# Will this change to a Trainium2 kernel pass its check?

The kernel runs 3 model parts in a row (fnetl, yuan, dsdec) on the 8 cores of one Trainium2 chip. It is written with Tile and Bass and kept as a source tree under src/, which a build step joins into one file. The check builds it, runs it in the instruction-level simulator with the race detector on, and compares the outputs with a reference. The source before the change passes.

## The change

~~~diff
--- a/src/common/kit.py
+++ b/src/common/kit.py
@@ -10,7 +10,7 @@
         self.evacs = 0
     def warm(self, us, bank=7):
         ps = self.ps.take(bank)
-        for _ in range(int(us / 0.22)):
+        for _ in range(int(us / 0.3)):
             self.nc.tensor.matmul(ps[:, :], self.ident[:], self.sb["zeros"][:], start=True, stop=True)
     def evac(self, out, in_, scale=None):
         self.evacs += 1
--- a/src/common/thin_mlp.py
+++ b/src/common/thin_mlp.py
@@ -4,7 +4,7 @@
     return [(b, min(P, half - b)) for b in range(0, half, P)]
 def gate_up(k, shared, w, half, bank):
     ps = k.ps.take(bank)
-    thin.project(k, ps, shared, lambda kt: [w[:, kt, g // 2, (g % 2) * half : (g % 2 + 1) * half] for g in range(GROUPS)])
+    thin.project(k, ps, shared, lambda kt: [w(kt)[:, g // 2, (g % 2) * half : (g % 2 + 1) * half] for g in range(GROUPS)])
     return ps
 def hidden(k, ps, half, rstd, s, hid):
     low, high = slice(0, 64), slice(64, P)
--- a/src/dsdec/config.py
+++ b/src/dsdec/config.py
@@ -10,6 +10,7 @@
 EPS = 1e-6
 SCALE = 0.072168784
 HALF = 342
+EARLY = 4
 PAD = 32
 SHARDS = {
     "dsdec_w_q": (None, SPLIT),
--- a/src/dsdec/finish.py
+++ b/src/dsdec/finish.py
@@ -1,6 +1,6 @@
 from src.common import thin, thin_mlp
 from src.common.types import ALU, GROUPS, P
-from src.dsdec.config import ALL_HEADS, CC, EPS, FIRST, HALF, HEADS, SEQS
+from src.dsdec.config import ALL_HEADS, CC, EARLY, EPS, FIRST, HALF, HEADS, SEQS
 from src.yuan.config import BULK
 def mixed(k, banks):
     nc, drow, cT, mixT = k.nc, k.sb["d.drow"], k.sb["d.cT"], k.sb["d.mixT"]
@@ -27,10 +27,13 @@
     x2, x = k.sb["d.x2"], k.sb["y.y1T"][:, :, BULK:]
     k.nc.vector.tensor_tensor(x2[:], thin.own_sum(k, banks[0]), x, op=ALU.add)
     thin.share(k, x2[:], k.cols["dsdec_g_m own"], ("d.xg", "d.sqt", "d.row"), banks[1])
+def weights(k):
+    first, rest = k.sb["d.wgu0"], k.sb["d.wgu1"]
+    return lambda kt: first[:, kt] if kt < EARLY else rest[:, kt - EARLY]
 def gate_up(k, banks):
     sb = k.sb
     rstd = thin.rstd(k, sb["d.small"], banks[1], EPS)
-    ps = thin_mlp.gate_up(k, sb["land.rows"], sb["d.wgu"], HALF, banks[0])
+    ps = thin_mlp.gate_up(k, sb["land.rows"], weights(k), HALF, banks[0])
     thin_mlp.hidden(k, ps, HALF, rstd, sb["d.s"], sb["d.hid"])
 def down(k, banks):
     sb = k.sb
--- a/src/dsdec/plan.py
+++ b/src/dsdec/plan.py
@@ -2,7 +2,7 @@
 from src.common.steps import STEP
 from src.common.stream import Load, down_parts, gate_up_parts, pieces, tiles
 from src.common.types import BF16, CORES, F32, P
-from src.dsdec.config import CC, HALF, HEADS, KV, LAT, PAD, ROT, ROW, S, SEQS, SI
+from src.dsdec.config import CC, EARLY, HALF, HEADS, KV, LAT, PAD, ROT, ROW, S, SEQS, SI
 BLOCKS = 3
 ROWS = SEQS * PAD
 def bufs():
@@ -25,7 +25,8 @@
         b("uv", (P, CC, HEADS * P), BF16, "sum", "mix"),
         b("turner", (P, P), BF16, "norm1", "query"),
         b("wo", (P, HEADS, 2048), BF16, "query", "mix"),
-        b("wgu", (P, 16, 2, 2 * HALF), BF16, "mix", "end"),
+        b("wgu0", (P, EARLY, 2, 2 * HALF), BF16, "query", "end"),
+        b("wgu1", (P, 16 - EARLY, 2, 2 * HALF), BF16, "mix", "end"),
         b("wd", (P, 2, BLOCKS, 2048), BF16, "mix", "end"),
         b("gc", (SEQS, LAT), BF16, "start", "attend"),
         b("cs", (SEQS, 2, 32), BF16, "start", "attend"),
@@ -81,8 +82,12 @@
     load("wkv", whole("w_kv"), "sum")
     load("uv", heads("w_uv"), "sum")
     cache(2, "query")
-    load("wo", whole("w_o"), "query")
-    load("wgu", lambda t, ins: gate_up_parts(t, ins["dsdec_w_gate"], ins["dsdec_w_up"]), "mix")
+    for half, step in enumerate(("query", "mix")):
+        rows = slice(half * EARLY * P, (EARLY, 16)[half] * P)
+        gate_up = lambda t, ins, rows=rows: gate_up_parts(t, ins["dsdec_w_gate"][rows, :], ins["dsdec_w_up"][rows, :])
+        load(f"wgu{half}", gate_up, step)
+        if half == 0:
+            load("wo", whole("w_o"), step)
     load("wd", lambda t, ins: down_parts(t, ins["dsdec_w_down"], HALF), "mix")
     return out
 
--- a/src/fnetl/mlp.py
+++ b/src/fnetl/mlp.py
@@ -17,8 +17,8 @@
             nc.scalar.activation(out, in_, ACT.Gelu_apprx_tanh, bias=bias)
         yield 1.1
 def down(k, par, banks, send=True):
-    nc, hT, w = k.nc, k.sb["f.hT." + par], k.sb["f.wdn"]
-    part = k.sb["f.part." + par]
+    nc, hT, w, part = k.nc, k.sb["f.hT." + par], k.sb["f.wdn"], k.sb["f.part." + par]
+    held = []
     for j, (first, n) in enumerate(TILES):
         rows = 8 * n
         for h in range(2):
@@ -26,10 +26,18 @@
             for m in range(HK):
                 lhsT = hT[:, m, 8 * first : 8 * first + rows]
                 nc.tensor.matmul(ps[:rows, :], lhsT, w[:, m, h * 512 : (h + 1) * 512], start=m == 0, stop=m == HK - 1)
-            k.evac(part[:rows, j, h * 512 : (h + 1) * 512], ps[:rows, :])
-        if send:
-            scatter(k, par, j)
+            held.append((part[:rows, j, h * 512 : (h + 1) * 512], ps[:rows, :]))
         yield 1.8
+        if j or send:
+            yield from copied(k, par, held, j if send else None)
+    yield from copied(k, par, held, None)
+def copied(k, par, held, tile):
+    if held:
+        while held:
+            k.evac(*held.pop(0))
+        if tile is not None:
+            scatter(k, par, tile)
+        yield 0.01
 def scatter(k, par, j):
     rows = 8 * TILES[j][1]
     part, recv = k.sb["f.part." + par], k.sb["f.recv." + par]
--- a/src/schedule.py
+++ b/src/schedule.py
@@ -1,4 +1,3 @@
-import itertools
 from concourse import bass
 from src.common import exchange, order, setup, vectors
 from src.common.kit import Kit
@@ -33,56 +32,55 @@
     dft.own_rows(k)
     vectors.load_own(k)
     dft.positions(k)
+    vectors.columns(k)
+    vectors.run(k)
 def fnet(k):
     norm1.run(k, dft.features(k))
     k.stream.pump(STEP["norm1"])
-    vectors.columns(k)
     norm1.fold(k, 2)
-    vectors.run(k)
     norm1.residual(k)
     prepare.masks(k)
     prepare.swap(k)
     cache.pads(k)
     cache.rotation(k)
     k.warm(3)
-    fold = prepare.fold(k)
-    order.together(mlp.up(k, "odd", (0, 1, 2, 3)), itertools.islice(fold, 4))
-    order.together(mlp.down(k, "odd", (0, 1, 2, 3)), itertools.islice(fold, 3))
-    order.run(fold)
-    k.stream.pump(STEP["norm2"])
+    order.run(mlp.up(k, "odd", (0, 1, 2, 3)))
+    order.run(mlp.down(k, "odd", (0, 1, 2, 3)))
     order.run(mlp.up(k, "even", FILL))
     norm2.run(k, "odd", norm2.sums(k, "odd", (0, 1)))
     k.filler.add("down.even", mlp.down(k, "even", FILL, send=False))
     k.filler.fill(3.5)
     handover.send(k, (2, 3))
+    order.run(prepare.fold(k))
     k.filler.finish("down.even")
     prepare.tables(k, 0)
-    k.warm(4)
+    k.warm(3)
 def yuan(k):
     qkv.run(k)
     for j in range(3):
         mlp.scatter(k, "even", j)
-    k.stream.pump(STEP["att"])
+    k.stream.pump(STEP["qkv"])
     attend.last_scores(k, 0)
     scored = attend.bulk_scores(k, (4, 5))
     attend.last_mix(k, (1, 2))
     thin_path.project(k, 3)
+    k.stream.pump(STEP["att"])
     order.run(attend.bulk_softmax(k, scored))
     k.nc.scalar.preload_act_table(ACT.Silu)
     k.warm(3)
     k.stream.pump(STEP["o"])
     order.run(attend.bulk_mix(k, scored, (6, 7, 4, 5)))
-    k.filler.add("norm2.even", norm2.even(k, (6, 7)))
     k.filler.add("o.bulk", bulk_o.project(k, FILL))
+    k.filler.fill(1.5)
     thin_path.attended(k, (0, 1))
     k.filler.finish("o.bulk")
+    order.run(norm2.even(k, (6, 7)))
+    order.run(cache.turn_up_keys(k, FILL))
     thin_path.gate_up(k, (2, 3))
-    order.run(cache.turn_up_keys(k, FILL))
     k.stream.pump(STEP["mlp"])
     order.run(cache.turn_cache(k, 0, FILL))
     thin_path.down(k, (0, 1))
-    k.filler.add("sum.bulk", bulk_o.attended(k, (4, 5, 6)))
-    k.filler.finish("sum.bulk")
+    order.run(bulk_o.attended(k, (4, 5, 6)))
     thin_path.finish(k, (2, 3))
 def dsdec(k):
     k.stream.pump(STEP["sum"])
@@ -90,32 +88,32 @@
     query.run(k, (0, 1, 2, 3))
     k.stream.pump(STEP["query"])
     order.run(bulk_mlp.token_norms(k, (4, 5)))
+    k.filler.add("gate_up", bulk_mlp.gate_up(k, FILL))
     order.run(cache.turn_cache(k, 2, FILL))
-    k.filler.add("gate_up", bulk_mlp.gate_up(k, FILL))
-    k.filler.fill(2)
     newtoken.run(k, 3)
     dsdec_attend.queries(k, 0)
+    k.filler.fill(2)
     scored = dsdec_attend.scores(k, 1)
     total = dsdec_attend.soften(k, *scored)
-    k.filler.fill(3)
+    k.filler.fill(2)
     dsdec_attend.flip(k, (0, 3))
     dsdec_attend.mix(k, total, 1)
     k.stream.pump(STEP["mix"])
-    k.filler.fill(3)
+    k.filler.fill(6)
     finish.mixed(k, (0, 2, 3))
     finish.project(k, 1)
-    norm2.store(k, "odd")
-    k.filler.fill(4)
+    k.filler.fill(6)
     finish.attended(k, (0, 2))
-    k.filler.fill(5)
+    k.filler.fill(6)
     finish.gate_up(k, (0, 1))
     k.filler.fill(2)
     finish.down(k, (2, 3))
-    norm2.output(k)
-    k.filler.fill(4)
-    finish.output(k, (0, 1))
     k.filler.finish("gate_up")
     k.filler.add("down", bulk_mlp.down(k, FILL))
+    k.filler.fill(2)
+    norm2.store(k, "odd")
+    finish.output(k, (0, 1))
+    norm2.output(k)
     k.filler.finish("down")
     order.run(bulk_mlp.output(k, (4, 5, 6, 7)))
 
--- a/src/yuan/plan.py
+++ b/src/yuan/plan.py
@@ -9,8 +9,8 @@
         return Buf("y." + name, shape, dtype, STEP[born], STEP[dies], landing, on)
     return [
         b("w3", (P, DK, 3, 256), BF16, "norm1", "qkv"),
-        b("whigh", (P, DK, 3, 256), BF16, "norm1", "down"),
-        b("tmp", (P, 2, 768), F32, "up", "down"),
+        b("whigh", (P, DK, 3, 256), BF16, "norm1", "over"),
+        b("tmp", (P, 2, 2, 768), F32, "down", "over"),
         b("cs", (P, 3, 2, P), BF16, "norm1", "over"),
         b("csT", (P, 2, T), F32, "over", "qkv"),
         b("swap", (P, P), BF16, "norm1", "qkv"),
@@ -30,7 +30,7 @@
         b("mixT", (P, HEADS, T), BF16, "att", "mlp"),
         b("wo", (P, HEADS, 2048), BF16, "norm1", "mlp"),
         b("wgu", (P, 2 * DK, 2, 2 * HALF), BF16, "norm1", "end"),
-        b("wd", (P, 2, BLOCKS, 2048), BF16, "norm2", "end"),
+        b("wd", (P, 2, BLOCKS, 2048), BF16, "qkv", "end"),
         b("small", (P, 2), F32, "mlp", "mlp"),
         b("part", (P, 512), BF16, "att", "sum"),
         b("x2", (P, 2, 32), F32, "o", "query"),
@@ -75,6 +75,6 @@
     load("cs", rotary)
     load("wo", lambda t, ins: pieces(t[:], tiles(ins["yuan_w_o"][:, :])))
     load("wgu", lambda t, ins: gate_up_parts(t, ins["yuan_w_gate"], ins["yuan_w_up"]))
-    load("wd", lambda t, ins: down_parts(t, ins["yuan_w_down"], HALF), "norm2")
+    load("wd", lambda t, ins: down_parts(t, ins["yuan_w_down"], HALF), "qkv")
     return out
 
--- a/src/yuan/prepare.py
+++ b/src/yuan/prepare.py
@@ -3,9 +3,10 @@
 def fold(k):
     nc, w3, high, tmp, gain = k.nc, k.sb["y.w3"], k.sb["y.whigh"], k.sb["y.tmp"], k.cols["yuan_g_a"]
     for d in range(DK):
-        low, part = flat(w3[:, d]), tmp[:, d % 2, :]
-        nc.scalar.mul(part, low, gain[:, d : d + 1])
-        nc.vector.scalar_tensor_tensor(low, flat(high[:, d]), gain[:, DK + d : DK + d + 1], part, op0=ALU.mult, op1=ALU.add)
+        low, up = tmp[:, d % 2, 0, :], tmp[:, d % 2, 1, :]
+        nc.scalar.mul(low, flat(w3[:, d]), gain[:, d : d + 1])
+        nc.scalar.mul(up, flat(high[:, d]), gain[:, DK + d : DK + d + 1])
+        nc.gpsimd.tensor_tensor(flat(w3[:, d]), low, up, op=ALU.add)
         yield 0
 def flat(ap):
     return ap.rearrange("p m n -> p (m n)")
--- a/src/yuan/thin_path.py
+++ b/src/yuan/thin_path.py
@@ -17,7 +17,7 @@
 def gate_up(k, banks):
     sb = k.sb
     rstd = thin.rstd(k, sb["y.small"], banks[1], EPS)
-    ps = thin_mlp.gate_up(k, sb["land.rows"], sb["y.wgu"], HALF, banks[0])
+    ps = thin_mlp.gate_up(k, sb["land.rows"], lambda kt: sb["y.wgu"][:, kt], HALF, banks[0])
     thin_mlp.hidden(k, ps, HALF, rstd, sb["y.s"], sb["y.hid"])
 def down(k, banks):
     sb = k.sb
~~~

## Review

The change moves fold in fnet, moves pumps, splits dsdec wgu, defers evacuations in fnetl down, and resizes lifetimes. First question: what order of calls does src/schedule.py hold before the change?

~~~text
$ cat -n src/schedule.py | sed -n '1,80p'
1	import itertools
2	from concourse import bass
3	from src.common import exchange, order, setup, vectors
4	from src.common.kit import Kit
5	from src.common.steps import STEP
6	from src.common.types import ACT
7	from src.dsdec import attend as dsdec_attend
8	from src.dsdec import cache, finish, newtoken, query
9	from src.dsdec import plan as dsdec_plan
10	from src.fnetl import dft, handover, mlp, norm1, norm2
11	from src.fnetl import plan as fnetl_plan
12	from src.yuan import attend, bulk_mlp, bulk_o, prepare, qkv, thin_path
13	from src.yuan import plan as yuan_plan
14	FILL = (4, 5, 6, 7)
15	def run(tc, ins, outs):
16	    bufs = setup.bufs() + vectors.bufs() + fnetl_plan.bufs() + yuan_plan.bufs() + dsdec_plan.bufs()
17	    loads = fnetl_plan.loads() + yuan_plan.loads() + dsdec_plan.loads()
18	    with tc.sbuf_pool(name="arena", bufs=1) as sbuf, tc.psum_pool(name="banks", bufs=1) as psum:
19	        k = Kit(tc, ins, outs, sbuf, psum, bufs, loads)
20	        k.bass, k.filler = bass, order.Filler()
21	        k.out_landings = {**norm2.landings(k.nc), **bulk_mlp.landings(k.nc)}
22	        landings = k.sb.landings() + [t[:, :, :] for t in k.out_landings.values()]
23	        dft.pads(k)
24	        k.stream.pump(STEP["start"])
25	        with exchange.opened(tc, landings) as k.ex, tc.manual_schedule():
26	            begin(k)
27	            fnet(k)
28	            yuan(k)
29	            dsdec(k)
30	def begin(k):
31	    setup.run(k)
32	    dft.tables(k)
33	    dft.own_rows(k)
34	    vectors.load_own(k)
35	    dft.positions(k)
36	def fnet(k):
37	    norm1.run(k, dft.features(k))
38	    k.stream.pump(STEP["norm1"])
39	    vectors.columns(k)
40	    norm1.fold(k, 2)
41	    vectors.run(k)
42	    norm1.residual(k)
43	    prepare.masks(k)
44	    prepare.swap(k)
45	    cache.pads(k)
46	    cache.rotation(k)
47	    k.warm(3)
48	    fold = prepare.fold(k)
49	    order.together(mlp.up(k, "odd", (0, 1, 2, 3)), itertools.islice(fold, 4))
50	    order.together(mlp.down(k, "odd", (0, 1, 2, 3)), itertools.islice(fold, 3))
51	    order.run(fold)
52	    k.stream.pump(STEP["norm2"])
53	    order.run(mlp.up(k, "even", FILL))
54	    norm2.run(k, "odd", norm2.sums(k, "odd", (0, 1)))
55	    k.filler.add("down.even", mlp.down(k, "even", FILL, send=False))
56	    k.filler.fill(3.5)
57	    handover.send(k, (2, 3))
58	    k.filler.finish("down.even")
59	    prepare.tables(k, 0)
60	    k.warm(4)
61	def yuan(k):
62	    qkv.run(k)
63	    for j in range(3):
64	        mlp.scatter(k, "even", j)
65	    k.stream.pump(STEP["att"])
66	    attend.last_scores(k, 0)
67	    scored = attend.bulk_scores(k, (4, 5))
68	    attend.last_mix(k, (1, 2))
69	    thin_path.project(k, 3)
70	    order.run(attend.bulk_softmax(k, scored))
71	    k.nc.scalar.preload_act_table(ACT.Silu)
72	    k.warm(3)
73	    k.stream.pump(STEP["o"])
74	    order.run(attend.bulk_mix(k, scored, (6, 7, 4, 5)))
75	    k.filler.add("norm2.even", norm2.even(k, (6, 7)))
76	    k.filler.add("o.bulk", bulk_o.project(k, FILL))
77	    thin_path.attended(k, (0, 1))
78	    k.filler.finish("o.bulk")
79	    thin_path.gate_up(k, (2, 3))
80	    order.run(cache.turn_up_keys(k, FILL))
~~~

Lines 36 to 79 hold the old order: prepare.fold runs beside mlp.up and mlp.down odd, and vectors.columns follows norm1.run. The plan of yuan changes three buffers. Which lifetimes do the yuan buffers have?

~~~text
$ cat -n src/yuan/plan.py | sed -n '1,79p'
1	from src.common.arena import Buf
2	from src.common.steps import STEP
3	from src.common.stream import Load, down_parts, gate_up_parts, pieces, tiles
4	from src.common.types import BF16, CORES, F32, P
5	from src.yuan.config import BULK, DK, HALF, HEADS, SLOT, T, TILES
6	BLOCKS = 3
7	def bufs():
8	    def b(name, shape, dtype, born, dies, landing=False, on=""):
9	        return Buf("y." + name, shape, dtype, STEP[born], STEP[dies], landing, on)
10	    return [
11	        b("w3", (P, DK, 3, 256), BF16, "norm1", "qkv"),
12	        b("whigh", (P, DK, 3, 256), BF16, "norm1", "down"),
13	        b("tmp", (P, 2, 768), F32, "up", "down"),
14	        b("cs", (P, 3, 2, P), BF16, "norm1", "over"),
15	        b("csT", (P, 2, T), F32, "over", "qkv"),
16	        b("swap", (P, P), BF16, "norm1", "qkv"),
17	        b("rope", (P, 3, T), F32, "qkv", "o"),
18	        b("plain", (P, 2, T), BF16, "qkv", "qkv"),
19	        b("turned", (P, 2, 2, T), F32, "qkv", "qkv"),
20	        b("in", (P, CORES, SLOT // 2), F32, "start", "o", True),
21	        b("vin", (P, DK, T), BF16, "qkv", "qkv"),
22	        b("qT", (P, HEADS, T), BF16, "qkv", "o"),
23	        b("kT", (P, HEADS, T), BF16, "qkv", "o"),
24	        b("v", (P, 3, HEADS * P), BF16, "qkv", "o"),
25	        b("mask", (P, P + 64), BF16, "norm1", "o"),
26	        b("p", (P, 2, T), F32, "att", "o"),
27	        b("pn", (P, 5, T), BF16, "att", "o"),
28	        b("pT", (P, 2, 4 * P), BF16, "att", "o"),
29	        b("stat", (P, 16), F32, "att", "o"),
30	        b("mixT", (P, HEADS, T), BF16, "att", "mlp"),
31	        b("wo", (P, HEADS, 2048), BF16, "norm1", "mlp"),
32	        b("wgu", (P, 2 * DK, 2, 2 * HALF), BF16, "norm1", "end"),
33	        b("wd", (P, 2, BLOCKS, 2048), BF16, "norm2", "end"),
34	        b("small", (P, 2), F32, "mlp", "mlp"),
35	        b("part", (P, 512), BF16, "att", "sum"),
36	        b("x2", (P, 2, 32), F32, "o", "query"),
37	        b("xg", (P, 2, 32), BF16, "o", "query"),
38	        b("sqt", (P, 2, 32), BF16, "o", "query"),
39	        b("row", (1, 32), F32, "o", "query"),
40	        b("s", (P, HALF), BF16, "mlp", "mlp"),
41	        b("hid", (P, HALF), BF16, "mlp", "mlp"),
42	        b("hidT", (P, BLOCKS, 64), BF16, "mlp", "sum"),
43	        b("resT", (P, 2, T), BF16, "qkv", "sum"),
44	        b("partb", (P, 16, BULK), BF16, "o", "sum"),
45	        b("partd", (P, 16, BULK), BF16, "end", "end"),
46	        b("recvb", (P, CORES, 2, BULK), BF16, "start", "sum", on="land.bulk1"),
47	        b("x2T", (P, 2, BULK), F32, "sum", "end"),
48	        b("x2g", (P, 2, BULK), BF16, "sum", "query"),
49	        b("sq", (P, 2, BULK), BF16, "sum", "sum"),
50	        b("ssrow", (1, BULK), F32, "sum", "query"),
51	        b("ss", (CORES, BULK), F32, "start", "attend", True),
52	        b("xall", (P, CORES, 2, BULK), BF16, "start", "end", on="land.bulk0"),
53	        b("tok", (P, 4), F32, "attend", "attend"),
54	        b("diag", (P, 3, P), F32, "attend", "attend"),
55	        b("r2", (P, BULK), F32, "attend", "end"),
56	        b("gs", (P, 2, 2, BULK), BF16, "attend", "end"),
57	        b("hb", (P, 2 * BLOCKS, BULK), BF16, "attend", "end"),
58	        b("recvd", (P, CORES, 2, BULK), BF16, "start", "end", on="land.bulk1"),
59	        b("y1T", (P, 2, T), BF16, "sum", "end"),
60	        b("rows", (P, 3, 256), BF16, "end", "end"),
61	    ]
62	def loads():
63	    out = []
64	    def load(buf, parts, step="norm1"):
65	        out.append(Load("y." + buf, parts, STEP[step]))
66	    def qkv(half):
67	        rows = slice(half * DK * P, (half + 1) * DK * P)
68	        return lambda t, ins: [(t[:, :, i, :], tiles(ins["yuan_" + n][rows, :])) for i, n in enumerate(("w_q", "w_k", "w_v"))]
69	    def rotary(t, ins):
70	        tables = [(i, ins["yuan_" + n]) for i, n in enumerate(("cos", "sin"))]
71	        full = [(t[:, :2, i, :64], table[: 2 * P, :].rearrange("(t p) f -> p t f", p=P)) for i, table in tables]
72	        return full + [(t[: T - 2 * P, 2, i, :64], table[2 * P :, :]) for i, table in tables]
73	    load("w3", qkv(0))
74	    load("whigh", qkv(1))
75	    load("cs", rotary)
76	    load("wo", lambda t, ins: pieces(t[:], tiles(ins["yuan_w_o"][:, :])))
77	    load("wgu", lambda t, ins: gate_up_parts(t, ins["yuan_w_gate"], ins["yuan_w_up"]))
78	    load("wd", lambda t, ins: down_parts(t, ins["yuan_w_down"], HALF), "norm2")
79	    return out
~~~

y.wd moves to qkv, y.whigh and y.tmp to over. Which lifetimes do the fnetl buffers have, which could now lie on the same bytes?

~~~text
$ cat -n src/fnetl/plan.py | sed -n '1,66p'
1	from src.common import vectors
2	from src.common.arena import Buf
3	from src.common.steps import STEP
4	from src.common.stream import Load, pieces, tiles
5	from src.common.types import BF16, F32, P
6	from src.fnetl.config import BASE, DK, HALF, HK, ROWS, T, TI, TILES, TOKENS
7	X1 = {"odd": ("land.bulk0", 0), "even": ("land.bulk0", 3072)}
8	X2 = {"odd": ("land.bulk1", 0), "even": ("land.bulk0", 0)}
9	def bufs():
10	    def b(name, shape, dtype, born, dies, on=("", 0)):
11	        return Buf("f." + name, shape, dtype, STEP[born], STEP[dies], on=on[0], at=on[1])
12	    out = [
13	        b("rows", (ROWS, 2, T), BF16, "start", "dft"),
14	        *(b(f"x{i}", (P, 1024), BF16, "start", "dft") for i in range(TI)),
15	        b("xres", (ROWS, 1024), BF16, "start", "norm1"),
16	        b("tT", (P, TI, 2 * ROWS), BF16, "start", "dft"),
17	        b("aT", (P, DK, 2 * ROWS), BF16, "dft", "dft"),
18	        *(b(f"{n}{i}", (P, 2, 1024), BF16, "start", "dft") for n in ("cosd", "sind") for i in range(DK // 2)),
19	        b("gain1", (ROWS, 1024), BF16, "start", "norm1"),
20	        b("affine2", (ROWS, 2, 1024), BF16, "start", "o"),
21	        b("bias", (ROWS, 1024), F32, "start", "norm1"),
22	        b("wup", (P, DK, 512), BF16, "start", "down"),
23	        b("wdn", (P, HK, 1024), BF16, "start", "norm2"),
24	        b("v", (ROWS, 1024), F32, "norm1", "norm1"),
25	        b("xhat", (ROWS, 1024), BF16, "norm1", "norm1"),
26	        b("res", (ROWS, 1024), F32, "norm1", "o"),
27	        b("src1", (P, 2, DK, HALF), BF16, "norm1", "down"),
28	        b("small", (P, 64), F32, "norm1", "o"),
29	        b("bup", (P, HK), F32, "dft", "down"),
30	        b("shift", (P, DK), BF16, "dft", "norm1"),
31	        b("v2", (ROWS, 1024), F32, "norm2", "o"),
32	        b("y", (ROWS, 1024), BF16, "norm2", "gate"),
33	        b("over", (P, 200), F32, "norm2", "over"),
34	        b("diag", (HALF, HALF), F32, "norm2", "over"),
35	    ]
36	    for par in BASE:
37	        out += [
38	            b("x1T." + par, (P, 8, DK, HALF), BF16, "start", "down", on=X1[par]),
39	            b("hT." + par, (P, HK, TOKENS), BF16, "up", "norm2"),
40	            b("part." + par, (P, len(TILES), 1024), BF16, "down", "att"),
41	            b("recv." + par, (P, len(TILES), 1024), BF16, "start", "over", on=X2[par]),
42	        ]
43	    return out
44	def rows_of(ap, parity):
45	    return ap.rearrange("(r two) d -> two r d", two=2)[parity]
46	def loads():
47	    out = []
48	    def load(buf, parts):
49	        out.append(Load("f." + buf, parts, STEP["start"]))
50	    def own_tables(t, ins):
51	        tables = enumerate((ins["fnetl_cos_t"], ins["fnetl_sin_t"]))
52	        return [
53	            (t[base : base + HALF, i, :], rows_of(table[:, :], 1 if par == "odd" else 0))
54	            for i, table in tables
55	            for par, base in BASE.items()
56	        ]
57	    load("rows", own_tables)
58	    for i in range(TI):
59	        load(f"x{i}", lambda t, ins, i=i: [(t[:], ins["fnetl_x"][i * P : (i + 1) * P, :])])
60	    out.extend(vectors.loads())
61	    for i in range(DK // 2):
62	        for buf, table in (("cosd", "fnetl_cos_d"), ("sind", "fnetl_sin_d")):
63	            load(f"{buf}{i}", lambda t, ins, i=i, table=table: [(t[:], tiles(ins[table][2 * i * P : 2 * (i + 1) * P, :]))])
64	    load("wup", lambda t, ins: pieces(t[:], tiles(ins["fnetl_w_m0up"][:, :])))
65	    load("wdn", lambda t, ins: pieces(t[:], tiles(ins["fnetl_w_m0down"][:, :])))
66	    return out
~~~

The deferral in mlp.down concerns this file. In what order do up and down take banks from the given four, and when does scatter send?

~~~text
$ cat -n src/fnetl/mlp.py | sed -n '1,36p'
1	from src.common.types import ACT, P
2	from src.fnetl.config import BLOCK, DK, HALF, HK, TILES, TOKENS
3	def by_core(ap):
4	    view = ap.rearrange("p (r q) -> p r q", q=HALF)
5	    return view[:, :, :32].rearrange("p r (j q) -> p r j q", q=BLOCK), view[:, :, 32:]
6	def by_tile(ap):
7	    full = ap[:, : 16 * BLOCK].rearrange("p (j r q) -> p r j q", r=8, q=BLOCK)
8	    return full, ap[:, 16 * BLOCK :].rearrange("p (r q) -> p r q", r=8)
9	def up(k, par, banks):
10	    nc, x1T, hT, w = k.nc, k.sb["f.x1T." + par], k.sb["f.hT." + par], k.sb["f.wup"]
11	    for m in range(HK):
12	        ps = k.ps.next(banks)
13	        for d in range(DK):
14	            nc.tensor.matmul(ps[:, :TOKENS], w[:, d, m * P : (m + 1) * P], x1T[:, :, d, :], start=d == 0, stop=d == DK - 1)
15	        bias = k.sb["f.bup"][:, m : m + 1]
16	        for out, in_ in zip(by_tile(hT[:, m, :]), by_core(ps[:, :TOKENS])):
17	            nc.scalar.activation(out, in_, ACT.Gelu_apprx_tanh, bias=bias)
18	        yield 1.1
19	def down(k, par, banks, send=True):
20	    nc, hT, w = k.nc, k.sb["f.hT." + par], k.sb["f.wdn"]
21	    part = k.sb["f.part." + par]
22	    for j, (first, n) in enumerate(TILES):
23	        rows = 8 * n
24	        for h in range(2):
25	            ps = k.ps.next(banks)
26	            for m in range(HK):
27	                lhsT = hT[:, m, 8 * first : 8 * first + rows]
28	                nc.tensor.matmul(ps[:rows, :], lhsT, w[:, m, h * 512 : (h + 1) * 512], start=m == 0, stop=m == HK - 1)
29	            k.evac(part[:rows, j, h * 512 : (h + 1) * 512], ps[:rows, :])
30	        if send:
31	            scatter(k, par, j)
32	        yield 1.8
33	def scatter(k, par, j):
34	    rows = 8 * TILES[j][1]
35	    part, recv = k.sb["f.part." + par], k.sb["f.recv." + par]
36	    k.ex.scatter(recv[:rows, j, :], part[:rows, j, :], "R (S q) n -> S (R q) n")
~~~

The held list in down fits banks: at most four tiles for four banks, and the last copied finds none; handover uses banks 2 and 3. A new hazard is f.y, which dies at gate (fnetl/plan.py line 32) while norm2.store moves after finish.down. What do store, even and output read?

~~~text
$ cat -n src/fnetl/norm2.py | sed -n '1,33p'
1	from src.common import norms
2	from src.common.types import BF16
3	from src.fnetl.config import BASE, D, EPS, HALF, TILES
4	def own(par):
5	    return slice(BASE[par], BASE[par] + HALF)
6	def sums(k, par, banks):
7	    recv, out = k.sb["f.recv." + par], []
8	    for h, bank in enumerate(banks):
9	        ps = k.ps.take(bank)
10	        for j, (_, n) in enumerate(TILES):
11	            rhs = recv[: 8 * n, j, h * 512 : (h + 1) * 512]
12	            k.nc.tensor.matmul(ps[own(par), :], k.select[: 8 * n, j, :], rhs, start=j == 0, stop=j == len(TILES) - 1)
13	        out.append(ps[own(par), :])
14	    return out
15	def run(k, par, parts):
16	    nc, rows = k.nc, own(par)
17	    v, y, res, small, affine = (k.sb["f." + n] for n in ("v2", "y", "res", "small", "affine2"))
18	    mean, rstd = norms.added_stats(k, v[rows, :], parts, res[rows, :], small[rows, 16:32], EPS)
19	    norms.centered_gain(nc, v[rows, :], v[rows, :], mean, affine[rows, 0, :])
20	    norms.scaled_bias(nc, y[rows, :], v[rows, :], rstd, affine[rows, 1, :])
21	def landings(nc):
22	    return {par: nc.dram_tensor("f_out_" + par, [8, HALF, D], BF16) for par in BASE}
23	def store(k, par):
24	    k.ex.gather(k.out_landings[par][:, :, :], k.sb["f.y"][own(par), :], "R q d -> S R q d")
25	def output(k):
26	    rows = k.outs[0][:, :].rearrange("(r q two) d -> two r q d", q=HALF, two=2)
27	    for par in BASE:
28	        k.nc.sync.dma_start(out=rows[1 if par == "odd" else 0], in_=k.out_landings[par][:, :, :])
29	def even(k, banks):
30	    run(k, "even", sums(k, "even", banks))
31	    yield 1.4
32	    store(k, "even")
33	    yield 0.1
~~~

store reads f.y (norm2.py line 24), and the bytes of f.y stay open. A nearer hazard: norm2.even reads f.recv.even on land.bulk0 and moves behind o.bulk. y.xall also lies on land.bulk0. How does Exchange order remote writes with readers of a landing?

~~~text
$ cat -n src/common/exchange.py | sed -n '1,18p'
1	from contextlib import contextmanager
2	from src.common.types import ALL
3	SEMS = 40
4	class Exchange:
5	    def __init__(self, cc):
6	        self.cc, self.free = cc, list(cc.sems)
7	    def gather(self, dst, src, pattern):
8	        self.send([(dst, src)], repeat=pattern)
9	    def scatter(self, dst, src, pattern):
10	        self.send([(dst, src)], rearrange=pattern)
11	    def send(self, pairs, **pattern):
12	        arrived = self.free.pop(0)
13	        inc = sum(self.cc.remote_dma_broadcast_einops(dst, src, remote_sem=arrived, **pattern) for dst, src in pairs)
14	        self.cc.wait_inc(arrived, inc, acquire=[dst for dst, _ in pairs])
15	@contextmanager
16	def opened(tc, landings):
17	    with tc.collective(replica_groups=ALL, sems=SEMS, shared_outs=landings) as cc:
18	        yield Exchange(cc)
~~~

Exchange.send posts a broadcast, then wait_inc acquires the landing. Which function of bulk_o sends the scatter to y.recvb and the gather to y.xall, after which receive?

~~~text
$ cat -n src/yuan/bulk_o.py | sed -n '1,36p'
1	from src.common.types import ACT, CORES, P
2	from src.yuan.config import BULK, HEADS
3	def project(k, banks):
4	    nc, mixT, wo, part = k.nc, k.sb["y.mixT"], k.sb["y.wo"], k.sb["y.partb"]
5	    for m in range(16):
6	        ps = k.ps.next(banks, cols=BULK)
7	        for h in range(HEADS):
8	            nc.tensor.matmul(ps[:, :], wo[:, h, m * P : (m + 1) * P], mixT[:, h, :BULK], start=h == 0, stop=h == HEADS - 1)
9	        k.evac(part[:, m, :], ps[:, :])
10	        yield 0.3
11	    k.ex.scatter(k.sb["y.recvb"][:], part[:], "R p (S m) t -> S p R m t")
12	    yield 0
13	def own_sum(k, recv, m, bank, extra=None):
14	    ps = k.ps.take(bank, cols=BULK)
15	    for r in range(CORES):
16	        k.nc.tensor.matmul(ps[:, :], k.ident[:], recv[:, r, m, :], start=r == 0, stop=extra is None and r == CORES - 1)
17	    if extra is not None:
18	        k.nc.tensor.matmul(ps[:, :], k.ident[:], extra, start=False, stop=True)
19	    return ps
20	def attended(k, banks):
21	    nc, x2T, x2g, sq = k.nc, k.sb["y.x2T"], k.sb["y.x2g"], k.sb["y.sq"]
22	    for m in range(2):
23	        ps = own_sum(k, k.sb["y.recvb"], m, banks[m], k.sb["y.resT"][:, m, :BULK])
24	        gain = k.cols["yuan_g_m own"][:, m : m + 1]
25	        nc.vector.tensor_scalar_mul(x2g[:, m, :], ps[:, :], gain)
26	        nc.scalar.activation(sq[:, m, :], ps[:, :], ACT.Square)
27	        nc.vector.tensor_copy(x2T[:, m, :], ps[:, :])
28	        yield 1.2
29	    sums = k.ps.take(banks[2], cols=BULK, rows=1)
30	    for m in range(2):
31	        nc.tensor.matmul(sums[:, :], k.sb["one_bf"][:], sq[:, m, :], start=m == 0, stop=m == 1)
32	    nc.scalar.copy(k.sb["y.ssrow"][:], sums[:, :])
33	    yield 0.3
34	    k.ex.gather(k.sb["y.ss"][:], k.sb["y.ssrow"][:], "R p t -> S (R p) t")
35	    k.ex.gather(k.sb["y.xall"][:], x2g[:], "R p m t -> S p R m t")
36	    yield 0
~~~

The thin steps between o.bulk and the bulk sums may order the cores. What does each thin step send and receive?

~~~text
$ cat -n src/yuan/thin_path.py | sed -n '1,29p'
1	from src.common import thin, thin_mlp
2	from src.common.types import ALU, GROUPS
3	from src.yuan.config import BULK, EPS, HALF, HEADS
4	SHARE = ("y.xg", "y.sqt", "y.row")
5	def project(k, bank):
6	    mixT, wo = k.sb["y.mixT"], k.sb["y.wo"]
7	    ps = k.ps.take(bank)
8	    for h in range(HEADS):
9	        for g in range(GROUPS):
10	            w = thin.sums_columns(wo[:, h, :], g)
11	            k.nc.tensor.matmul(thin.group(ps, g)[:, :], mixT[:, h, BULK:], w, start=h == 0, stop=h == HEADS - 1)
12	    thin.reduce(k, ps, k.sb["y.part"])
13	def attended(k, banks):
14	    x2 = k.sb["y.x2"]
15	    k.nc.vector.tensor_tensor(x2[:], thin.own_sum(k, banks[0]), k.sb["y.resT"][:, :, BULK:], op=ALU.add)
16	    thin.share(k, x2[:], k.cols["yuan_g_m own"], SHARE, banks[1])
17	def gate_up(k, banks):
18	    sb = k.sb
19	    rstd = thin.rstd(k, sb["y.small"], banks[1], EPS)
20	    ps = thin_mlp.gate_up(k, sb["land.rows"], sb["y.wgu"], HALF, banks[0])
21	    thin_mlp.hidden(k, ps, HALF, rstd, sb["y.s"], sb["y.hid"])
22	def down(k, banks):
23	    sb = k.sb
24	    thin_mlp.turn_hidden(k, sb["y.hid"], sb["y.hidT"], HALF, banks[0])
25	    thin.reduce(k, thin_mlp.down(k, sb["y.hidT"], sb["y.wd"], HALF, banks[1]), sb["y.part"])
26	def finish(k, banks):
27	    y1 = k.sb["y.y1T"][:, :, BULK:]
28	    k.nc.vector.tensor_tensor(y1, thin.own_sum(k, banks[0]), k.sb["y.x2"][:], op=ALU.add)
29	    thin.share(k, y1, k.cols["dsdec_g_a own"], SHARE, banks[1])
~~~

The thin exchange goes through thin.reduce, thin.own_sum and thin.share. What do reduce, own_sum, share and rstd read and send?

~~~text
$ cat -n src/common/thin.py | sed -n '1,44p'
1	from src.common import norms
2	from src.common.types import ACT, ALU, CORES, GROUP, GROUPS, P
3	T = 32
4	KT = 16
5	WIDTH = 64
6	def group(ps, g):
7	    return ps[g * GROUP : (g + 1) * GROUP]
8	def lhs(shared, kt):
9	    return shared[:, kt // 2, kt % 2, :]
10	def project(k, ps, shared, columns, kts=range(KT)):
11	    for kt in kts:
12	        for g, w in enumerate(columns(kt)):
13	            n = w.free_size()
14	            k.nc.tensor.matmul(group(ps, g)[:, :n], lhs(shared, kt), w, start=kt == kts[0], stop=kt == kts[-1])
15	def sums_columns(w, g):
16	    return w.rearrange("p (s g c) -> p g s c", g=GROUPS, c=WIDTH)[:, g]
17	def reduce(k, ps, part):
18	    k.nc.vector.tensor_copy(part[:], ps[:, :])
19	    k.ex.scatter(k.sb["land.parts"][:], part[:], "R p (S c) -> S p R c")
20	def own_sum(k, bank):
21	    ps, parts = k.ps.take(bank, cols=2 * T), k.sb["land.parts"]
22	    half = k.ident[:].rearrange("p (m h t) -> p h m t", m=2, h=2)
23	    for r in range(CORES):
24	        for h in range(2):
25	            rows = slice(h * WIDTH, (h + 1) * WIDTH)
26	            k.nc.tensor.matmul(ps[rows, :], parts[:, r, :], half[:, h], start=r == 0, stop=r == CORES - 1)
27	    return ps[:, :].rearrange("p (m t) -> p m t", m=2)
28	def share(k, x, gain, bufs, bank):
29	    nc = k.nc
30	    xg, sq, row = (k.sb[b] for b in bufs)
31	    nc.vector.tensor_tensor(xg[:], x, gain.unsqueeze(2).to_broadcast([P, 2, T]), op=ALU.mult)
32	    k.ex.gather(k.sb["land.rows"][:], xg[:], "R p m t -> S p R m t")
33	    nc.scalar.activation(sq[:], x, ACT.Square)
34	    ps = k.ps.take(bank, cols=T, rows=1)
35	    for m in range(2):
36	        nc.tensor.matmul(ps[:, :], k.sb["one_bf"][:], sq[:, m, :], start=m == 0, stop=m == 1)
37	    nc.scalar.copy(row[:], ps[:, :])
38	    k.ex.gather(k.sb["land.squares"][:], row[:], "R p t -> S (R p) t")
39	def rstd(k, small, bank, eps):
40	    ps, squares = k.ps.take(bank, cols=2), k.sb["land.squares"]
41	    for g in range(GROUPS):
42	        k.nc.tensor.matmul(group(ps, g)[:, 0:1], squares[:], k.sb["mean_of"][:, 0:1], start=True, stop=True)
43	    norms.rsqrt(k, small[:, 0:1], ps[:, 0:1], eps)
44	    return small[:, 0:1]
~~~

If nothing else orders cores, B's sums of f.recv.even now follow its recvb send, and A may gather y.xall into the same land.bulk0. In which library file and lines is wait_inc defined?

~~~text
$ grep -rnE 'def wait_inc|def remote_dma_broadcast_einops|shared_outs:|def collective\(' lib/concourse
(library or docs, not printed)
~~~

The grep pointed to tile.py lines 692, 727, 952 and 2266. On which engine does wait_inc stand?

~~~text
$ cat -n lib/concourse/tile.py | sed -n '690,769p'
(library or docs, not printed)
~~~

By its docstring, a wait_inc on a semaphore that is not a kept one, called without block_collective, executes nothing itself; whatever the same core does later with the buffers in acquire= waits for the arrivals, as do some other accesses that the docstring lists. Does the broadcast at line 952 itself wait for receivers to finish reading?

~~~text
$ cat -n lib/concourse/tile.py | sed -n '952,1031p'
(library or docs, not printed)
~~~

Apart from the wait for the entry barrier, lines 952 to 1009 show no wait of a broadcast for readers on the peers. The bytes of f.y were not shown by any line. Does the check report unordered accesses to land.bulk0?

## Verdict

1. schedule.py moves norm2.even, formerly queued ahead of o.bulk, behind finish("o.bulk").
2. norm2.sums reads f.recv.even, at offset 0 of land.bulk0 (fnetl/plan.py line 8). y.xall also lies on land.bulk0 (yuan/plan.py line 52), without its own offset.
3. Before, core B's PE read f.recv.even ahead of its o.bulk matmuls, whose results B scatters to y.recvb (bulk_o.py line 11). Core A's bulk_o.attended needs y.recvb before it gathers y.xall (lines 23 and 35). This ordered B's read before A's write.
4. Now B sends y.recvb, and the rows and squares of thin.share, before those sums. B's next sends, the norm2.even store and the parts of thin_path.down, are acquired by A for the reads in norm2.output and thin_path.finish, which follow the y.xall gather.
5. Exchange uses wait_inc without blocking (tile.py lines 745 to 752). There is no handshake per send in the lines read. B's read and A's write are then unordered.
6. The held PSUM tiles in mlp.down number at most four on four banks, and handover uses banks 2 and 3, so this hazard is closed.
7. Open: placement of the resized buffers; f.y, which dies at gate, read by the odd store, which moves after finish.down. The race of step 5 weighs most.

Forecast: data race.

## The check

~~~text
tile_stack_fnetl_yuan_dsdec.py: 38 modules, 1609 lines
E   concourse.bass_interp.WorkerRaceCondition: Worker process crashed during simulation: 2 (exit code 1), 3 (exit code 1), 4 (exit code 1), 5 (exit code 1), 6 (exit code 1), 7 (exit code 1), 8 (exit code 1)
E   Worker 2 raised bass_rust.RaceCondition: Multi-core race on land.bulk0_103: prior op issued by core 1, current op issued by core 0 (detected on core 1)
E   WRITE(land.bulk0_103) without proper synchronization with prior op READ(land.bulk0_103) which is core 1 PE instruction #899, but this WRITE is only synchronized with core 1 PE instructions through #897.
E   Prior Instruction I-1123 :  PE Matmult wait:S[DVE_88]>=107 out=[dt.float32@ps6_89_1122_set+32768:[[512, 40], [1, 512]]] in=[dt.bfloat16@land.bulk0_103_set:[[5632, 128], [1, 512]], dt.bfloat16@select_209_set:[[120, 128], [1, 40]]] start_tensor_calc=True stop_tensor_calc=False tile_size=(128, 64) tile_position=(0, 64) ldweights=False  update:S[PE_88]++1 layer=timed_kernel
E   Current Instruction I-1354 :  PL RemoteDMABroadcastHostgenTriggerAnt wait:S[DMAHOSTGEN1_88]>=64 out=[dt.bfloat16@land.bulk0_103_set:[[5632, 128], [1, 4608]]] in=[dt.bfloat16@y.x2g_1319_set:[[576, 128], [1, 576]]] contiguous_bytes=1152 remote_sem=141 remote_sem_name=collective_16_88 local_sem_update=SyncUpdate(sync_type='semaphore', id=175, ant_name='DMAHOSTGEN1_88', update_mode='sem-add-imm', update_value=16, update_reg=None) src_stride_d=0 src_stride_i=262144 src_stride_j=0 dst_stride_s=1152 dst_stride_i=262144 dst_stride_j=0 dim_i=128 dim_j=1 dst_shared=False cce=0 cce_dtype=0 replica_group_size=8 port_peer_only=False  layer=timed_kernel
E   Prior READ AP: PhysicalAccessPattern(ap=[[5632, 128], [1, 512]], offset=0, dtype=dt.bfloat16, dynamic_ap_info=None, memref='land.bulk0_103', memsetref='land.bulk0_103_set', shape_register=None, bass_ap=None)
E   Current WRITE AP: PhysicalAccessPattern(ap=[[5632, 128], [1, 576]], offset=0, dtype=dt.bfloat16, dynamic_ap_info=None, memref='land.bulk0_103', memsetref='land.bulk0_103_set', shape_register=None, bass_ap=None)
E   Shadow view of prior READ:1009
E   Shadow view of current WRITE:1279
E   Prior Instruction Traceback:
E     File "test_sim_stack_fnetl_yuan_dsdec.py", line 1161, in test_tile_stack_fnetl_yuan_dsdec
E       _rtest()
E     File "test_sim_stack_fnetl_yuan_dsdec.py", line 867, in test_tile_stack_fnetl_yuan_dsdec
E       _ret = tile_stack_fnetl_yuan_dsdec_kernel(tc, ins, outs)
E     File "src/main.py:8, in tile_stack_fnetl_yuan_dsdec_kernel
E       schedule__run(tc, ins, outs)
E     File "src/schedule.py:27, in schedule__run
E       schedule__yuan(k)
E     File "src/schedule.py:77, in schedule__yuan
E       common_order__run(fnetl_norm2__even(k, (6, 7)))
E     File "src/common/order.py:19, in common_order__run
E       for _ in job:
E     File "src/fnetl/norm2.py:30, in fnetl_norm2__even
E       fnetl_norm2__run(k, "even", fnetl_norm2__sums(k, "even", banks))
E     File "src/fnetl/norm2.py:12, in fnetl_norm2__sums
E       k.nc.tensor.matmul(ps[fnetl_norm2__own(par), :], k.select[: 8 * n, j, :], rhs, start=j == 0, stop=j == len(fnetl_config__TILES) - 1)
E   Current Instruction Traceback:
E     File "test_sim_stack_fnetl_yuan_dsdec.py", line 1161, in test_tile_stack_fnetl_yuan_dsdec
E       _rtest()
E     File "test_sim_stack_fnetl_yuan_dsdec.py", line 867, in test_tile_stack_fnetl_yuan_dsdec
E       _ret = tile_stack_fnetl_yuan_dsdec_kernel(tc, ins, outs)
E     File "src/main.py:8, in tile_stack_fnetl_yuan_dsdec_kernel
E       schedule__run(tc, ins, outs)
E     File "src/schedule.py:27, in schedule__run
E       schedule__yuan(k)
E     File "src/schedule.py:83, in schedule__yuan
E       common_order__run(yuan_bulk_o__attended(k, (4, 5, 6)))
E     File "src/common/order.py:19, in common_order__run
E       for _ in job:
E     File "src/yuan/bulk_o.py:35, in yuan_bulk_o__attended
...
E       trigger = self.tc.nc.gpsimd.remote_dma_broadcast_einops(
E     File "concourse/bass.py", line 830, in remote_dma_broadcast_einops
E   (The other workers' errors are in this exception's `raised`, and on stderr.)
1 failed
~~~

## Finding the cause

The check names the core 1 PE read in norm2.py line 12 and the core 0 write from bulk_o.py line 35, both at offset 0 of land.bulk0. Does the read run in order again when norm2.even is queued ahead of o.bulk?

The race detector reports that the gather of y.xall by core 0 (bulk_o.py line 35) writes land.bulk0 while the read of f.recv.even by core 1 (norm2.py line 12) is PE instruction 899 and the write is ordered only through 897. Changed schedule.py line 77 runs norm2.even after k.filler.finish("o.bulk"), so the sums follow the scatter to y.recvb (bulk_o.py line 11). That arrival is what bulk_o.attended needs before it gathers. Formerly norm2.even was first in the filler, so core 1 finished these PE reads before the matmuls whose results it scattered, and the arrival ordered them before the write of core 0.

~~~diff
--- a/src/schedule.py
+++ b/src/schedule.py
@@ -70,11 +70,11 @@
     k.warm(3)
     k.stream.pump(STEP["o"])
     order.run(attend.bulk_mix(k, scored, (6, 7, 4, 5)))
+    k.filler.add("norm2.even", norm2.even(k, (6, 7)))
     k.filler.add("o.bulk", bulk_o.project(k, FILL))
     k.filler.fill(1.5)
     thin_path.attended(k, (0, 1))
     k.filler.finish("o.bulk")
-    order.run(norm2.even(k, (6, 7)))
     order.run(cache.turn_up_keys(k, FILL))
     thin_path.gate_up(k, (2, 3))
     k.stream.pump(STEP["mlp"])
~~~

The race on land.bulk0 should be gone, since the reads of f.recv.even precede the o.bulk matmuls on PE. The kernel likely passes; the placement of f.y against tiles born at end remains unread, so a failure there is possible.

~~~text
tile_stack_fnetl_yuan_dsdec.py: 38 modules, 1609 lines
Relative error of output 0 in the simulator: 2.918e-03
Relative error of output 1 in the simulator: 5.867e-03
Relative error of output 2 in the simulator: 6.548e-03
1 passed
~~~

The fix was run again with one part left out at a time (lines of the changed kernel):
- src/schedule.py:73: needed; without it: E   concourse.bass_interp.WorkerRaceCondition: Worker process crashed during simulation: 1 (exit code 1), 2 (exit code 1), 3 (exit code 1), 4 (exit code 1), 5 (exit code 1), 6 (exit code 1), 7 (exit c
- src/schedule.py:77: needed; without it: E   concourse.bass_interp.WorkerRaceCondition: Worker process crashed during simulation: 1 (exit code 1), 2 (exit code 1), 3 (exit code 1), 4 (exit code 1), 5 (exit code 1), 6 (exit code 1), 7 (exit c

## Why

In the changed src/schedule.py, norm2.even runs after k.filler.finish("o.bulk"), so each core's PE reads f.recv.even, at offset 0 of land.bulk0, after the matmuls that feed its y.recvb scatter. The arrival of y.recvb, which bulk_o.attended needs before it gathers y.xall into the same landing, no longer covers those reads. The race detector reported core 1's PE read 899 against core 0's write, synchronized only through 897. With norm2.even queued ahead of o.bulk and the late call removed, the check passed. With either edit left out it ended in WorkerRaceCondition; those cut messages name no tensor.

In the source before the change and in the version that passed, the PE reads of f.recv.even came before the y.recvb scatter; in the changed version they came after it, and the y.xall gather raced with them.

Read before the verdict: src/schedule.py:1-80, src/yuan/plan.py:1-79, src/fnetl/plan.py:1-66, src/fnetl/mlp.py:1-36, src/fnetl/norm2.py:1-33, src/common/exchange.py:1-18, src/yuan/bulk_o.py:1-36, src/yuan/thin_path.py:1-29, src/common/thin.py:1-44, lib/concourse/tile.py:690-769, lib/concourse/tile.py:952-1031.
